# Will this change to a Trainium2 kernel pass its check?

The kernel runs 3 model parts in a row (qwen306, citri, f5) on the 8 cores of one Trainium2 chip. It is written with Tile and Bass and kept as a source tree under src/, which a build step joins into one file. The check builds it, runs it in the instruction-level simulator with the race detector on, and compares the outputs with a reference. The source before the change passes.

## The change

~~~diff
--- a/src/citri/config.py
+++ b/src/citri/config.py
@@ -7,6 +7,6 @@
 B_AT = (74, 72)
 POSITIONS = 640
 EPS = 1e-6
-WARM = {"halo": 7, "gelu": 8, "pool": (2, 4), "gate": (5, 6)}
+WARM = {"halo": 7, "gelu": 8, "down": 2, "pool": (2, 4), "gate": (5, 6)}
 EDGE = 52
 
--- a/src/citri/mix.py
+++ b/src/citri/mix.py
@@ -108,6 +108,7 @@
         for k0 in range(0, HT, 4):
             for i in range(3):
                 down(i, k0, k0 + 4)
+            warm(k, s, WARM["down"] if k0 < 8 else 0, 7)
         for i in range(3, CT):
             m = down(i)
         done = s.pe(m)
--- a/src/qwen306/qkv.py
+++ b/src/qwen306/qkv.py
@@ -16,6 +16,8 @@
         self.ws = {n: k.q[f"ws{n}"] for n, _, _ in QKV}
         self.pe_t, self.ev_t, self.pe_q, self.ev_q, self.roped, self.pe_r, self.ev_r, self.rstd, self.qk, self.ee, self.sums, self.head_r = ({} for _ in range(12))
     def step(self, t):
+        if t == 0:
+            warm(self.k, self.s, WARM_START, 5)
         if t == 1:
             self.project(0, "qk")
         if t < TILES:
@@ -27,6 +29,8 @@
             self.scale_weights()
         if 2 <= t <= TILES:
             self.project(t - 1)
+        if t == 5:
+            self.turn_heads(0)
         if t == 1:
             self.gains()
         if t < TILES:
@@ -37,7 +41,7 @@
             self.rope_tables(t - 2)
         if 3 <= t < TILES + 3:
             self.rotate(t - 3)
-        if t >= 4:
+        if t >= 5:
             self.turn_heads(t - 4)
     def turn_x(self, i):
         nc, q, s = self.k.nc, self.k.q, self.s
~~~

## Review

The change adds warm calls in mix.py and qkv.py and moves turn_heads(0) of qkv.py from the end of step 4 into step 5. This read is to show what the step function of src/qwen306/qkv.py does in order.

~~~text
$ cat -n src/qwen306/qkv.py | sed -n '1,80p'
1	from concourse import mybir
2	from src.common.mm import chain, cols, turn_blocks
3	from src.common.warm import warm
4	from src.qwen306.config import D, EPS, HEAD, KT, SCALE, TILES, WARM_START
5	from src.qwen306.plan import QKV
6	ALU, ACT = mybir.AluOpType, mybir.ActivationFunctionType
7	STEPS = TILES + 4
8	EAGER = 2
9	TURN_X, TURN_HEADS, PROJECT = (0, 7), 1, (2, 3, 4)
10	class Qkv:
11	    def __init__(self, k, s):
12	        self.k, self.s, st = k, s, k.q["stat"]
13	        self.ssx, self.ex, self.rx, self.eex = (st[:, 8 * i : 8 * i + 8] for i in range(4))
14	        self.ssh = st[:, 32:56].rearrange("p (i h) -> p i h", h=3)
15	        self.w, self.scaled = {n: k.stream.use(s, f"w{n}")[0].t for n, _, _ in QKV}, {}
16	        self.ws = {n: k.q[f"ws{n}"] for n, _, _ in QKV}
17	        self.pe_t, self.ev_t, self.pe_q, self.ev_q, self.roped, self.pe_r, self.ev_r, self.rstd, self.qk, self.ee, self.sums, self.head_r = ({} for _ in range(12))
18	    def step(self, t):
19	        if t == 1:
20	            self.project(0, "qk")
21	        if t < TILES:
22	            self.turn_x(t)
23	        if t == 1:
24	            self.project(0, "v")
25	        if t == 0:
26	            self.ones = self.s.dve(self.k.nc.vector.memset(self.k.q["V"][:, :, 128:129], 1.0))
27	            self.scale_weights()
28	        if 2 <= t <= TILES:
29	            self.project(t - 1)
30	        if t == 1:
31	            self.gains()
32	        if t < TILES:
33	            self.row_stats(t)
34	        if 2 <= t < TILES + 2:
35	            self.normed(t - 2)
36	        if t in (2, 3):
37	            self.rope_tables(t - 2)
38	        if 3 <= t < TILES + 3:
39	            self.rotate(t - 3)
40	        if t >= 4:
41	            self.turn_heads(t - 4)
42	    def turn_x(self, i):
43	        nc, q, s = self.k.nc, self.k.q, self.s
44	        bank = self.k.arena.bank16(TURN_X[i % 2])
45	        s.pe.need(self.ev_t.get(i - 2))
46	        self.pe_t[i] = s.pe(turn_blocks(s, bank, [q[f"xin{i}"][:, kk::8] for kk in range(KT)]))
47	        s.dve.need(self.pe_t[i], self.pe_q.get(i - 4))
48	        out = q["xT"][:, i % 4]
49	        if i < EAGER:
50	            self.ev_t[i] = s.dve(nc.vector.tensor_tensor(out=out, in0=bank.rearrange("p (k n) -> p k n", k=KT), in1=q["ga"][:].unsqueeze(2).to_broadcast([128, KT, 128]), op=ALU.mult))
51	        else:
52	            self.ev_t[i] = s.dve(nc.vector.tensor_copy(out.rearrange("p k n -> p (k n)"), bank))
53	        if i == 0:
54	            warm(self.k, s, WARM_START, 5)
55	    def row_stats(self, i):
56	        nc, q, s = self.k.nc, self.k.q, self.s
57	        col = lambda ap: ap[:, i : i + 1]
58	        x, junk, who = q[f"xin{i}"][:], q[f"junkx{i % 2}"][:], (s.act, s.dve)[i % 2]
59	        who.need(self.rstd.get(i - 2))
60	        if i % 2:
61	            a = s.dve(nc.vector.scalar_tensor_tensor(out=junk, in0=x, scalar=1.0, in1=x, op0=ALU.mult, op1=ALU.mult, accum_out=col(self.ssx)))
62	        else:
63	            a = s.act(nc.scalar.activation(junk, x, ACT.Square, accum_out=col(self.ssx)))
64	        s.pool.need(a)
65	        a = s.pool(nc.gpsimd.tensor_scalar(out=col(self.ex), in0=col(self.ssx), scalar1=1.0 / D, scalar2=EPS, op0=ALU.mult, op1=ALU.add))
66	        s.pool.need(a)
67	        self.ee[i] = s.pool(nc.gpsimd.tensor_scalar(out=col(self.eex), in0=col(self.ex), scalar1=EPS, scalar2=None, op0=ALU.mult))
68	        self.rstd[i] = s.pool(nc.gpsimd.tensor_tensor(out=col(self.rx), in0=col(self.ex), in1=self.k.consts.minus_half[:], op=ALU.pow))
69	    def scale_weights(self):
70	        nc, q, s = self.k.nc, self.k.q, self.s
71	        for name, _, n in QKV:
72	            for kk in range(KT):
73	                w, ws, g = cols(self.w[name], kk, n), cols(self.ws[name], kk, n), q["ga"][:, kk : kk + 1]
74	                if name == "v":
75	                    m = s.act(nc.scalar.activation(ws, w, ACT.Copy, scale=g))
76	                else:
77	                    m = s.dve(nc.vector.tensor_scalar(out=ws, in0=w, scalar1=g, scalar2=None, op0=ALU.mult))
78	            self.scaled[name] = m
79	    def gains(self):
80	        k, s, gain = self.k, self.s, self.k.arena.bank(5)[:, 0:256]
~~~

The step of qkv.py runs turn_heads last at t >= 4, so turn_heads(0) would move to t = 5 behind project(4) and before row_stats; a warm on bank argument 5 at lines 53-54 already exists and is repeated. turn_heads waits were not in those lines. Which banks, waits and marks do project, gains, normed, rotate and turn_heads use?

~~~text
$ cat -n src/qwen306/qkv.py | sed -n '79,158p'
79	    def gains(self):
80	        k, s, gain = self.k, self.s, self.k.arena.bank(5)[:, 0:256]
81	        k.consts.turn_rows(s, 0, 6, ())
82	        for j, n in enumerate(("g_qn", "g_kn")):
83	            m = k.nc.tensor.matmul(cols(gain, j), *reversed(k.consts.bias_row(n, 0, 128)), start=True, stop=True)
84	        s.act.need(s.pe(m))
85	        self.gain = s.act(k.nc.scalar.copy(k.q["gain"][:], gain))
86	    def rope_tables(self, kind):
87	        nc, q, s = self.k.nc, self.k.q, self.s
88	        s.dve.need(self.gain)
89	        wide = lambda e: q["gain"][:, 128 * kind + e : 128 * kind + e + 64].unsqueeze(1).to_broadcast([128, 8, 64])
90	        for e in (0, 64):
91	            nc.vector.tensor_tensor(out=q["ropeA"][:, :, kind, e : e + 64], in0=q["cos"][:], in1=wide(e), op=ALU.mult)
92	        nc.vector.scalar_tensor_tensor(out=q["ropeB"][:, :, kind, 0:64], in0=q["sin"][:], scalar=-1.0, in1=wide(64), op0=ALU.mult, op1=ALU.mult)
93	        self.tables = s.dve(nc.vector.tensor_tensor(out=q["ropeB"][:, :, kind, 64:128], in0=q["sin"][:], in1=wide(0), op=ALU.mult))
94	        s.ends_at(self.tables, q["gain"], q["cos"], q["sin"])
95	    def project(self, i, names="qkv"):
96	        nc, q, s = self.k.nc, self.k.q, self.s
97	        acc, r = self.k.arena.bank(PROJECT[i % 3]), self.ssh[:, i, :]
98	        s.pe.need(self.ev_t[i], self.ev_q.get(i - 3))
99	        for name, at, n in QKV:
100	            if name not in names:
101	                continue
102	            s.pe.need(self.scaled[name] if i >= EAGER else None)
103	            w = self.w[name] if i < EAGER else self.ws[name]
104	            m = chain(s, acc[:, at : at + n], [(q["xT"][:, i % 4, kk, :], cols(w, kk, n)) for kk in range(KT)])
105	        if "v" not in names:
106	            return
107	        self.pe_q[i] = s.pe(m)
108	        s.act.need(self.pe_q[i], self.sums.get(i - 2))
109	        for h in range(3):
110	            sums = s.act(nc.scalar.activation(q["junk"][:, i % 2, 128 * h : 128 * h + 128], acc[:, 128 * h : 128 * h + 128], ACT.Square, accum_out=r[:, h : h + 1]))
111	        self.sums[i] = sums
112	        s.pool.need(sums, self.ee.get(i))
113	        m = s.pool(nc.gpsimd.tensor_scalar(out=r, in0=r, scalar1=1.0 / HEAD, scalar2=self.eex[:, i : i + 1], op0=ALU.mult, op1=ALU.add))
114	        s.pool.need(m)
115	        s.pool.need(s.pool(nc.gpsimd.tensor_tensor(out=r, in0=r, in1=self.k.consts.minus_half[:].to_broadcast([128, 3]), op=ALU.pow)))
116	        self.head_r[i] = s.pool(nc.gpsimd.tensor_scalar(out=r[:, 2:3], in0=r[:, 2:3], scalar1=SCALE, scalar2=None, op0=ALU.mult))
117	    def normed(self, i):
118	        nc, q, s = self.k.nc, self.k.q, self.s
119	        acc = self.k.arena.bank(PROJECT[i % 3])
120	        s.act.need(self.head_r[i], self.roped.get(i - 2))
121	        for h in range(3):
122	            cut = slice(128 * h, 128 * h + 128)
123	            self.qk[i] = s.act(nc.scalar.activation(q["qk"][:, i % 2, cut], acc[:, cut], ACT.Identity, scale=self.ssh[:, i, h : h + 1]))
124	        s.act.need(self.rstd[i])
125	        self.ev_q[i] = s.act(nc.scalar.activation(q["V"][:, i, 0:128], acc[:, 384:512], ACT.Identity, scale=self.rx[:, i : i + 1]))
126	    def rotate(self, i):
127	        nc, q, s = self.k.nc, self.k.q, self.s
128	        s.dve.need(self.tables, self.qk[i])
129	        qk, t1, t2, rop = (q[n][:, i % 2, :] for n in ("qk", "t1", "t2", "rop"))
130	        a, b = q["ropeA"][:, i], q["ropeB"][:, i]
131	        for h0, h1, kind in ((0, 2, 0), (2, 3, 1)):
132	            cut = lambda ap, c0, c1: ap.rearrange("p (h e) -> p h e", e=128)[:, h0:h1, c0:c1]
133	            wide = lambda ap, c0, c1: ap[:, kind : kind + 1, c0:c1].to_broadcast([128, h1 - h0, c1 - c0])
134	            nc.vector.tensor_tensor(out=cut(t1, 0, 128), in0=cut(qk, 0, 128), in1=wide(a, 0, 128), op=ALU.mult)
135	            nc.vector.tensor_tensor(out=cut(t2, 0, 64), in0=cut(qk, 64, 128), in1=wide(b, 0, 64), op=ALU.mult)
136	            m = s.dve(nc.vector.tensor_tensor(out=cut(t2, 64, 128), in0=cut(qk, 0, 64), in1=wide(b, 64, 128), op=ALU.mult))
137	        s.dve.need(m, self.pe_r.get(i - 2))
138	        self.roped[i] = s.dve(nc.vector.tensor_tensor(out=rop, in0=t1, in1=t2, op=ALU.add))
139	    def turn_heads(self, i):
140	        nc, q, s = self.k.nc, self.k.q, self.s
141	        bank = self.k.arena.bank16(TURN_HEADS)[:, 0:384]
142	        s.pe.need(self.roped[i], self.ev_r.get(i - 1))
143	        self.pe_r[i] = s.pe(turn_blocks(s, bank, [cols(q["rop"][:, i % 2, :], h) for h in range(3)]))
144	        mover, dst, src = s.act if i > 5 else s.dve, q["qkT"][:, :, 128 * i : 128 * i + 128], bank.rearrange("p (h n) -> p h n", h=3)
145	        mover.need(self.pe_r[i])
146	        self.ev_r[i] = mover(nc.scalar.copy(dst, src) if i > 5 else nc.vector.tensor_copy(dst, src))
147	    def close(self):
148	        q, s = self.k.q, self.s
149	        for name, _, _ in QKV:
150	            self.k.stream.free(s, f"w{name}", self.pe_q[7])
151	            s.ends_at(self.pe_q[7], self.ws[name])
152	        s.ends_at(self.ev_t[7], q["ga"])
153	        s.ends_at(self.ev_q[7], q["stat"])
154	        for i in range(TILES):
155	            s.ends_at(self.roped[i], q[f"xin{i}"])
156	        s.ends_at(self.pe_q[7], q["xT"])
157	        s.ends_at(self.roped[7], *(q[n] for n in ("qk", "ropeA", "ropeB", "t1", "t2", "junk", "junkx0", "junkx1")), self.k.consts.minus_half)
158	        s.ends_at(self.pe_r[7], q["rop"])
~~~

Where are warm and its constants defined and called across src/?

~~~text
$ grep -rnE 'warm|WARM' src
src/citri/mix.py:5:from src.common.warm import warm
src/citri/mix.py:6:from src.citri.config import A_AT, B_AT, C, COLS, CT, EPS, HT, TAPS, WARM
src/citri/mix.py:29:            warm(k, s, WARM["halo"], 4)
src/citri/mix.py:76:        warm(k, s, WARM["gelu"], 7)
src/citri/config.py:10:WARM = {"halo": 7, "gelu": 8, "pool": (2, 4), "gate": (5, 6)}
src/citri/gate.py:6:from src.common.warm import warm
src/citri/gate.py:8:from src.citri.config import COLS, CT, POSITIONS, WARM
src/citri/gate.py:34:        warm(k, s, WARM["pool"][b], 4)
src/citri/gate.py:49:        warm(k, s, WARM["gate"][b], 4)
src/qwen306/config.py:10:WARM = 6
src/qwen306/config.py:11:WARM_START = 4
src/qwen306/qkv.py:3:from src.common.warm import warm
src/qwen306/qkv.py:4:from src.qwen306.config import D, EPS, HEAD, KT, SCALE, TILES, WARM_START
src/qwen306/qkv.py:54:            warm(self.k, s, WARM_START, 5)
src/qwen306/oproj.py:5:from src.common.warm import warm
src/qwen306/oproj.py:6:from src.qwen306.config import KT, OT, WARM
src/qwen306/oproj.py:42:            warm(k, s, WARM, 7)
src/common/norm.py:2:from src.common.warm import warm
src/common/norm.py:18:    warm(k, s, idle, spare)
src/common/warm.py:1:def warm(k, s, n, bank):
src/common/warm.py:3:        cols = k.arena.warm[:]
src/common/warm.py:6:        s.ends_at(s.pe(m), k.arena.warm, k.arena.psum[bank // 2])
src/common/arena.py:14:        self.warm = self.at("warm", [P, 512], BF16, KEEP + 4480)
src/common/consts.py:21:        fills = (self.ident, 0.0), (self.mask, 0.0), (self.ones, 2.0**-10), (self.eps6, 1e-6), (self.minus_half, -0.5), (self.ones32, 1.0), (self.kit.arena.warm, 0.0), (self.rows[2], 0.0)
src/f5/config.py:8:WARM = {"square": 4, "power": 4, "norm": 6, "gather": 8, "turn": 3, "fill": 3, "mix": 16}
src/f5/mlp.py:5:from src.common.warm import warm
src/f5/mlp.py:6:from src.f5.config import EPS, GATE_A, GATE_M, HT, KT, PARTS, SHIFT_M, WARM, WIDE
src/f5/mlp.py:26:    warm(k, s, WARM["mix"], 5)
src/f5/mlp.py:49:    warm(k, s, WARM["square"], 5)
src/f5/attention.py:5:from src.common.warm import warm
src/f5/attention.py:7:from src.f5.config import EPS, KT, QT, SCALE, WARM, source
src/f5/attention.py:21:        wide, m = spread_rstd(k, s, [f["sq"][:, i % 6, :] for i in range(KT)], [sq[i % 6 // 3] for i in range(KT)], 64, 1.0, EPS, 7, f["rs"], f["dg"], WARM["power"], 4)
src/f5/attention.py:22:        warm(k, s, WARM["norm"], 4)
src/f5/attention.py:36:    warm(k, s, WARM["gather"], 5)
src/f5/attention.py:52:        warm(k, s, WARM["turn"], 5)
src/f5/attention.py:63:    warm(k, s, WARM["turn"], 5)
src/f5/attention.py:93:            zero = self.k.arena.warm[:, 0:128]
src/f5/attention.py:95:            s.ends_at(s.pe(nc.tensor.matmul(bank, zero, zero, start=True, stop=True)), self.k.arena.warm)
src/f5/attention.py:147:        warm(k, s, WARM["fill"], 6)
src/f5/attention.py:151:        warm(k, s, WARM["fill"], 6)
~~~

rotate(i) waits on pe_r.get(i-2) at line 137, and the new turn_heads(0) is recorded before rotate(2) of t = 5. Hazards: a warm at t = 0 writing bank 5, warm operand unready, an unwaited bank 7 write in mix.py, and tile orders from ends_at. What does warm write and wait for?

~~~text
$ cat -n src/common/warm.py | sed -n '1,20p'
1	def warm(k, s, n, bank):
2	    if n:
3	        cols = k.arena.warm[:]
4	        for _ in range(n):
5	            m = k.nc.tensor.matmul(k.arena.bank(bank), cols[:, 0:128], cols, start=True, stop=True)
6	        s.ends_at(s.pe(m), k.arena.warm, k.arena.psum[bank // 2])
~~~

warm writes the bank with plain matmuls from arena.warm, without a need of its own, and ends_at names psum[bank // 2]. How does src/citri/mix.py use banks?

~~~text
$ cat -n src/citri/mix.py | sed -n '1,80p'
1	from concourse import mybir
2	from src.common.mm import blocks, chain, cols
3	from src.common.norm import rstd_diagonal, spread
4	from src.common.order import Section
5	from src.common.warm import warm
6	from src.citri.config import A_AT, B_AT, C, COLS, CT, EPS, HT, TAPS, WARM
7	from src.citri.halo import own_columns
8	ALU, ACT, AX = mybir.AluOpType, mybir.ActivationFunctionType, mybir.AxisListType
9	BACK = 1024.0 / C
10	def diagonals(k, s, b, part):
11	    for i in range(10 * part, 10 * part + 10):
12	        m = s.dve(k.nc.vector.tensor_scalar(out=k.t[f"dg{b}"][:, i, :], in0=k.consts.ident[:], scalar1=k.consts.col(f"taps{b}", i), scalar2=None, op0=ALU.mult))
13	    s.ends_at(m, k.t[f"dg{b}"], k.consts.cols[1], k.consts.ident)
14	def sums(k, x):
15	    x.all_gather((k.t["parts"][:], k.t["part"][:], "R p f -> S p R f"))
16	def y_of(k, b, i, n):
17	    at = (COLS[b] + 1) * (i // 3)
18	    return k.arena.bank(i % 3)[:, at : at + n]
19	def block(k, b):
20	    nc, t, c, ar = k.nc, k.t, k.consts, k.arena
21	    n, dg = COLS[b], k.t[f"dg{b}"]
22	    xc = [t[f"xc1{i}"] for i in range(CT)] if b else [t["xc0"][:, i, :] for i in range(CT)]
23	    part = lambda name: t[name][:, :, 0:n]
24	    part3 = lambda bank: bank[:, 0 : 3 * n].rearrange("p (k n) -> p k n", k=3)
25	    tap = c.where[f"taps{b}"][1]
26	    with Section(k, f"citri_mix{b}") as s:
27	        if b == 0:
28	            own = own_columns(k, s)
29	            warm(k, s, WARM["halo"], 4)
30	            s.pe.need(own)
31	        wide = lambda i: c.cols16[:, tap + i : tap + i + 1].to_broadcast([128, 128])
32	        m = chain(s, ar.bank(2)[:, 0:n], [(wide(j * CT + i), xc[i][:, j : j + n]) for i in range(CT) for j in range(TAPS)])
33	        s.act.need(s.pe(m))
34	        m = s.act(nc.scalar.activation(t["mean"][:, 0:n], ar.bank(2)[:, 0:n], ACT.Copy, scale=-1.0 / C))
35	        s.dve.need(m)
36	        s.dve(nc.vector.tensor_copy(t["h"][:, :, n : n + 1], c.span(f"b_a{b}").unsqueeze(2)))
37	        cen, sq, h = [], [], []
38	        gain = c.span(f"g_a{b}").unsqueeze(2).to_broadcast([128, CT, n])
39	        for g in range(2):
40	            u, three = part3(ar.bank(g)), slice(3 * g, 3 * g + 3)
41	            for i in range(3 * g, 3 * g + 3):
42	                m = chain(s, u[:, i - 3 * g, :], [(dg[:, j * CT + i, :], xc[i][:, j : j + n]) for j in range(TAPS)])
43	            conv = s.pe(m)
44	            s.dve.need(conv)
45	            cen.append(s.dve(nc.vector.tensor_tensor(out=part("cen")[:, three, :], in0=u, in1=t["mean"][:, 0:n].unsqueeze(1).to_broadcast([128, 3, n]), op=ALU.add)))
46	            s.act.need(cen[g])
47	            sq.append(s.act(nc.scalar.activation(part("sq")[:, three, :], part("cen")[:, three, :], ACT.Square)))
48	            s.dve.need(cen[g])
49	            h.append(s.dve(nc.vector.tensor_tensor(out=part("h")[:, three, :], in0=part("cen")[:, three, :], in1=gain[:, three, :], op=ALU.mult)))
50	        s.ends_at(cen[1], ar.psum[0])
51	        up = []
52	        items = [k.stream.use(s, f"cup{b}{g}") for g in range(3)]
53	        def project(g, tiles, k0=0, k1=CT):
54	            s.pe.need(items[g][1])
55	            for i in tiles:
56	                pairs = [(cols(blocks(items[g][0].t, CT)[:, kk, :], i), t["h"][:, kk, 0 : n + 1]) for kk in range(k0, k1)]
57	                m = chain(s, cols(ar.bank(4 + g), i, n + 1), pairs, [h[kk // 3] for kk in range(k0, k1)], first=not k0, more=k1 < CT)
58	            return m
59	        for k0 in (0, 3):
60	            for g in range(3):
61	                project(g, (0,), k0, k0 + 3)
62	        rest = rstd_diagonal(k, s, [t["sq"][:, i, :] for i in range(CT)], [sq[i // 3] for i in range(CT)], n, BACK, EPS, 3, t["rs"], t["diag"])
63	        next(rest)
64	        for g in range(2):
65	            up.append(s.pe(project(g, range(1, 4))))
66	        def bias(g):
67	            s.dve.need(up[g])
68	            added = ar.bank(4 + g)[:, 0 : 4 * n + 4].rearrange("p (k n) -> p k n", k=4)[:, :, n]
69	            return s.dve(nc.vector.tensor_tensor(out=t["bias"][:, 4 * g : 4 * g + 4], in0=added, in1=c.span(f"b_up{b}")[:, 4 * g : 4 * g + 4], op=ALU.add))
70	        biased = [bias(0)]
71	        rstd, m = spread(k, s, t["diag"], n, 3, next(rest))
72	        s.dve.need(m)
73	        spreaded = s.dve(nc.vector.tensor_copy(t["rstd"][:, 0:n], rstd))
74	        s.ends_at(spreaded, ar.psum[1])
75	        up.append(s.pe(project(2, range(1, 4))))
76	        warm(k, s, WARM["gelu"], 7)
77	        gelu, summed = [], []
78	        own = [(at, t["sums"][:, e]) for e, at in enumerate((slice(A_AT[b], A_AT[b] + 64), slice(B_AT[b], B_AT[b] + 16)))]
79	        def total(g):
80	            four = slice(4 * g, 4 * g + 4)
~~~

What stands around line 108 of src/citri/mix.py, before and after the inserted warm?

~~~text
$ cat -n src/citri/mix.py | sed -n '80,140p'
80	            four = slice(4 * g, 4 * g + 4)
81	            s.dve.need(gelu[g])
82	            for at, sums in own:
83	                m = s.dve(nc.vector.tensor_reduce(out=sums[:, four], in_=t["hid"][:, four, at], axis=AX.X, op=ALU.add))
84	            s.dve.need(m)
85	            summed.append(s.dve(nc.vector.tensor_tensor(out=t["hid"][:, four, n], in0=own[0][1][:, four], in1=own[1][1][:, four], op=ALU.add)))
86	        for g in range(3):
87	            if g:
88	                biased.append(bias(g))
89	            pre, four = t[f"pre{g % 2}"][:, :, 0:n], lambda ap: ap.unsqueeze(1).to_broadcast([128, 4, n])
90	            s.dve.need(up[g], spreaded, gelu[g - 2] if g > 1 else None)
91	            m = s.dve(nc.vector.tensor_tensor(out=pre, in0=ar.bank(4 + g)[:, 0 : 4 * n + 4].rearrange("p (k n) -> p k n", k=4)[:, :, 0:n], in1=four(t["rstd"][:, 0:n]), op=ALU.mult))
92	            s.ends_at(m, ar.psum[(4 + g) // 2])
93	            s.dve.need(m, biased[g])
94	            m = s.dve(nc.vector.tensor_tensor(out=pre, in0=pre, in1=t["bias"][:, 4 * g : 4 * g + 4].unsqueeze(2).to_broadcast([128, 4, n]), op=ALU.add))
95	            s.act.need(m)
96	            gelu.append(s.act(nc.scalar.activation(t["hid"][:, 4 * g : 4 * g + 4, 0:n], pre, ACT.Gelu_apprx_tanh)))
97	            s.ends_at(gelu[g], t[f"pre{g % 2}"])
98	            if g:
99	                total(g - 1)
100	        s.ends_at(m, t["rstd"], t["bias"])
101	        total(2)
102	        downs = [k.stream.use(s, f"cdown{b}{j}") for j in range(3)]
103	        def down(i, k0=0, k1=HT):
104	            for kk in range(k0, k1, 4):
105	                s.pe.need(summed[kk // 4], downs[kk // 4][1])
106	            pairs = [(cols(blocks(downs[kk // 4][0].t, 4)[:, kk % 4, :], i), t["hid"][:, kk, 0 : n + 1]) for kk in range(k0, k1)]
107	            return chain(s, y_of(k, b, i, n + 1), pairs, first=not k0, more=k1 < HT)
108	        for k0 in range(0, HT, 4):
109	            for i in range(3):
110	                down(i, k0, k0 + 4)
111	        for i in range(3, CT):
112	            m = down(i)
113	        done = s.pe(m)
114	        s.dve.need(done)
115	        for bank, banks in ((ar.psum[0], 2), (ar.psum[1], 1)):
116	            got = bank[:, 0 : 512 * banks].rearrange("p (a n) -> p a n", n=512)[:, :, n :: n + 1][:, :, 0:2]
117	            out = t["part"][:].rearrange("p (h a) -> p a h", h=2)[:, 0:2] if banks == 2 else t["part"][:].rearrange("p (h a) -> p a h", h=2)[:, 2:3]
118	            pooled = s.dve(nc.vector.tensor_copy(out, got))
119	        for j in range(3):
120	            k.stream.free(s, f"cup{b}{j}", up[j])
121	            k.stream.free(s, f"cdown{b}{j}", done)
122	        s.ends_at(conv, *(xc if b else [t["xc0"]]), dg, c.cols16)
123	        s.ends_at(sq[1], t["cen"])
124	        s.ends_at(cen[1], t["mean"])
125	        s.ends_at(up[2], t["h"], t["sq"])
126	        s.ends_at(done, t["hid"])
127	        s.ends_at(pooled, t["part"], t["sums"], *ar.psum)
128	        s.ends_at(h[1], c.cols[1])
129	        s.ends_at(biased[2], c.cols[2])
~~~

In mix.py the new warm stands between pieces of accumulation in banks 0 to 2. How do need, the call and ends_at order instructions in src/common/order.py?

~~~text
$ cat -n src/common/order.py | sed -n '1,80p'
1	from typing import NamedTuple
2	class Mark(NamedTuple):
3	    lane: object
4	    n: int
5	class Lane:
6	    def __init__(self, engine, sem):
7	        self.engine, self.sem, self.n, self.seen = engine, sem, 0, {}
8	    def __call__(self, inst):
9	        inst.then_inc(self.sem, 1)
10	        self.n += 1
11	        return Mark(self, self.n)
12	    def need(self, *marks):
13	        for m in marks:
14	            if m is not None and self.seen.get(m.lane, 0) < m.n:
15	                self.engine.wait_ge(m.lane.sem, m.n)
16	                self.seen[m.lane] = m.n
17	class Section:
18	    def __init__(self, kit, name):
19	        self.kit, self.name, nc = kit, name, kit.nc
20	        self.pe = Lane(nc.tensor, kit.sems["pe"])
21	        self.act = Lane(nc.scalar, kit.sems["act"])
22	        self.dve = Lane(nc.vector, kit.sems["dve"])
23	        self.pool = Lane(nc.gpsimd, kit.sems["pool"])
24	        self.sp = Lane(nc.sync, kit.sems["sp"])
25	        self.dmas, self.ends, self.done = {}, {}, {}
26	    def __enter__(self):
27	        self.guard = self.kit.tc.tile_critical(name=self.name, done=self.done)
28	        self.guard.__enter__()
29	        return self
30	    def dma(self, sem, out, in_, engine=None):
31	        lane = self.dmas.setdefault(id(sem), Lane(None, sem))
32	        (engine or self.kit.nc.sync).dma_start(out=out, in_=in_).then_inc(sem, 16)
33	        lane.n += 16
34	        return Mark(lane, lane.n)
35	    def ends_at(self, mark, *tensors):
36	        for t in tensors:
37	            self.ends[id(t)] = (t, mark)
38	    def __exit__(self, *exc):
39	        if exc[0] is None:
40	            for t, mark in self.ends.values():
41	                self.done.setdefault((mark.lane.sem, mark.n), []).append(t[:])
42	            for lane in (self.pe, self.act, self.dve, self.pool, self.sp, *self.dmas.values()):
43	                if lane.n:
44	                    self.done.setdefault((lane.sem, lane.n), [])
45	        return self.guard.__exit__(*exc)
~~~

ends_at replaces an earlier mark of the same tensor (order.py line 37), so in mix.py line 127 overwrites what warm sets for psum[3], and the DVE line 114 waits for done. The grep showed that consts.py line 21 fills arena.warm. How is the warm operand filled, and what do turn_rows and bias_row do?

~~~text
$ cat -n src/common/consts.py | sed -n '1,80p'
1	from concourse import mybir
2	from src.common.arena import BF16, F32, KEEP, P
3	ALU = mybir.AluOpType
4	FAR = -(2.0**100)
5	class Consts:
6	    def __init__(self, kit):
7	        self.kit, at = kit, kit.arena.at
8	        self.ident = at("ident", [P, P], BF16, KEEP)
9	        self.ones = at("ones", [P, P], BF16, KEEP + 256)
10	        self.mask = at("mask", [P, P], BF16, KEEP + 512)
11	        self.rows = [at(f"rows{i}", [P, P], BF16, KEEP + 768 + 256 * i) for i in range(3)]
12	        self.cols = [at(f"cols{i}", [P, P], F32, KEEP + 1536 + 512 * i) for i in range(3)]
13	        self.eps6 = at("eps6", [P, 1], F32, KEEP + 3072)
14	        self.minus_half = at("minus_half", [P, 1], F32, KEEP + 3104)
15	        self.ident32 = at("ident32", [P, P], F32, KEEP + 3200)
16	        self.ones32 = at("ones32", [P, P], F32, KEEP + 3712)
17	        self.cols16 = at("cols16", [P, P], BF16, KEEP + 4224)
18	        self.where, self.used = {}, [0, 0, 0]
19	    def build(self, s):
20	        nc = self.kit.nc
21	        fills = (self.ident, 0.0), (self.mask, 0.0), (self.ones, 2.0**-10), (self.eps6, 1e-6), (self.minus_half, -0.5), (self.ones32, 1.0), (self.kit.arena.warm, 0.0), (self.rows[2], 0.0)
22	        for t, value in fills:
23	            filled = s.dve(nc.vector.memset(t[:], value))
24	            s.ends_at(filled, t)
25	        s.pool.need(filled)
26	        for t, keep, fill in ((self.ident, ALU.not_equal, 1.0), (self.mask, ALU.is_ge, FAR)):
27	            m = s.pool(nc.gpsimd.affine_select(out=t[:], in_=t[:], pattern=[[-1, P]], compare_op=keep, fill=fill, base=0, channel_multiplier=1))
28	            s.ends_at(m, t)
29	        s.dve.need(m)
30	        s.ends_at(s.dve(nc.vector.tensor_copy(self.ident32[:], self.ident[:])), self.ident32)
31	    def place(self, name, page, n):
32	        self.where[name] = (page, self.used[page], n)
33	        self.used[page] += n
34	        assert self.used[page] <= P, name
35	        return self.where[name]
36	    def load_rows(self, s, sem, vectors, page, engine=None):
37	        mark = None
38	        for name, v in vectors.items():
39	            flat = v[:] if len(v.shape) == 1 else v[:, :].flatten()
40	            width = min(P, flat.shape[0])
41	            _, r, n = self.place(name, page, flat.shape[0] // width)
42	            mark = s.dma(sem, self.rows[page][r : r + n, 0:width], flat.rearrange("(r f) -> r f", f=width), engine)
43	        s.ends_at(mark, self.rows[page])
44	        return mark
45	    def turn_rows(self, s, page, bank, ready):
46	        nc, n = self.kit.nc, self.used[page]
47	        s.pe.need(*ready)
48	        t = self.kit.arena.bank16(bank)[:, 0:n]
49	        done = s.pe(nc.tensor.transpose(t, self.rows[page][0:n, :], self.ident[0:n, 0:n]))
50	        s.dve.need(done)
51	        mark = s.dve(nc.vector.tensor_copy(self.cols[page][:, 0:n], t))
52	        if page == 1:
53	            s.dve.need(mark)
54	            mark = s.dve(nc.vector.tensor_copy(self.cols16[:, 0:n], self.cols[1][:, 0:n]))
55	            s.ends_at(mark, self.cols16)
56	        s.ends_at(mark, self.cols[page], self.rows[page], self.ident, self.kit.arena.psum[bank // 2])
57	        return mark
58	    def col(self, name, i=0):
59	        page, r, _ = self.where[name]
60	        return self.cols[page][:, r + i : r + i + 1]
61	    def span(self, name):
62	        page, r, n = self.where[name]
63	        return self.cols[page][:, r : r + n]
64	    def bias_row(self, name, i, n):
65	        page, r, _ = self.where[name]
66	        rows = self.used[page]
67	        return self.rows[page][0:rows, :], self.ident[0:rows, r + i : r + i + 1].to_broadcast([rows, n])
~~~

A warm at t = 0 becomes the first PE work of the steps in qkv.py. What do the docs say on the entry waits and done= of a critical section?

~~~text
$ grep -rnE 'tile_critical|critical section|done=' docs
(library or docs, not printed)
~~~

The effect of a start=True matmul in bank 7 while banks 0 to 2 hold unfinished accumulation is undecided. What do the docs say on accumulation, start flags and banks?

~~~text
$ grep -rnE 'accumulat.*(bank|start|group)|start=True|zero region' docs
(library or docs, not printed)
~~~

By 02-psum.md, a start=True matmul on TRN2 clears has_written bits, not data, and only in the 2 KiB bank that holds the start of its output, on the 32-partition quadrants it writes. So a warm in bank 7 leaves the open groups of banks 0 to 2. 02-tile.md holds section rules from line 118 on. Which engine waits for which earlier access on entry?

~~~text
$ cat -n docs/trainium-docs/programming-models/02-tile.md | sed -n '116,170p'
(library or docs, not printed)
~~~

With done=, Tile holds an instruction of the body until what came before on its operand tensors is finished, and code after the section, where it depends on how the body used a listed tile, is made to wait for that tile's value (02-tile.md line 153). Readers of rop, roped, pe_r and ev_r decide whether the delay of turn_heads(0) loses a wait. Which lines of the whole of src/ use them?

~~~text
$ grep -rnE 'roped|pe_r\b|ev_r\b|"rop"|qkT|TURN_HEADS' src
src/qwen306/plan.py:17:    "rop": (41472, [P, 2, 384], BF16),
src/qwen306/plan.py:22:    "qkT": (45568, [P, 3, 1024], BF16),
src/qwen306/attention.py:23:            nc.tensor.matmul(acc[:, c0:c1], q["qkT"][:, h, 128 * i : 128 * i + 128], q["qkT"][:, 2, c0:c1], start=True, stop=c1 < n)
src/qwen306/attention.py:30:        keys = x.ev_r[ORDER[u // 2]]
src/qwen306/attention.py:33:        return ar.psum[u % 2], (keys, exp.get(u - 2), exp.get(u - 3), x.ev_r[7], x.ev_q[7], x.ev_q[6])
src/qwen306/attention.py:39:            self.a = a = Attention(k, s, [i + 1 for i in ORDER], q, self.scores, self.collect, self.room, lambda u: u < 2 * EARLY or 7 in x.ev_r, lambda t: t in (3, 5), lambda kt: (x.ev_q[kt], x.ones), lambda: (a.exp[2 * EARLY - 1],))
src/qwen306/attention.py:48:            s.ends_at(a.score[15], q["qkT"], k.consts.mask)
src/qwen306/qkv.py:9:TURN_X, TURN_HEADS, PROJECT = (0, 7), 1, (2, 3, 4)
src/qwen306/qkv.py:17:        self.pe_t, self.ev_t, self.pe_q, self.ev_q, self.roped, self.pe_r, self.ev_r, self.rstd, self.qk, self.ee, self.sums, self.head_r = ({} for _ in range(12))
src/qwen306/qkv.py:120:        s.act.need(self.head_r[i], self.roped.get(i - 2))
src/qwen306/qkv.py:129:        qk, t1, t2, rop = (q[n][:, i % 2, :] for n in ("qk", "t1", "t2", "rop"))
src/qwen306/qkv.py:137:        s.dve.need(m, self.pe_r.get(i - 2))
src/qwen306/qkv.py:138:        self.roped[i] = s.dve(nc.vector.tensor_tensor(out=rop, in0=t1, in1=t2, op=ALU.add))
src/qwen306/qkv.py:141:        bank = self.k.arena.bank16(TURN_HEADS)[:, 0:384]
src/qwen306/qkv.py:142:        s.pe.need(self.roped[i], self.ev_r.get(i - 1))
src/qwen306/qkv.py:143:        self.pe_r[i] = s.pe(turn_blocks(s, bank, [cols(q["rop"][:, i % 2, :], h) for h in range(3)]))
src/qwen306/qkv.py:144:        mover, dst, src = s.act if i > 5 else s.dve, q["qkT"][:, :, 128 * i : 128 * i + 128], bank.rearrange("p (h n) -> p h n", h=3)
src/qwen306/qkv.py:145:        mover.need(self.pe_r[i])
src/qwen306/qkv.py:146:        self.ev_r[i] = mover(nc.scalar.copy(dst, src) if i > 5 else nc.vector.tensor_copy(dst, src))
src/qwen306/qkv.py:155:            s.ends_at(self.roped[i], q[f"xin{i}"])
src/qwen306/qkv.py:157:        s.ends_at(self.roped[7], *(q[n] for n in ("qk", "ropeA", "ropeB", "t1", "t2", "junk", "junkx0", "junkx1")), self.k.consts.minus_half)
src/qwen306/qkv.py:158:        s.ends_at(self.pe_r[7], q["rop"])
src/f5/plan.py:34:    "qkT": (63488, [P, 2, 512], BF16),
src/f5/attention.py:58:        out.append(s.dve(nc.vector.tensor_tensor(out=f["qkT"][:, j, :], in0=f["t1"][:, j, :], in1=f["t2"][:, j, :], op=ALU.add)))
src/f5/attention.py:72:    s.ends_at(out[1], *(f[n] for n in ("t1", "t2", "turn", "cosT", "sinT", "qkT")), ar.psum[2])
src/f5/attention.py:85:            self.score[i, h] = s.pe(nc.tensor.matmul(bank, f["qkT"][rows, 0, 128 * i : 128 * i + 128], f["qkT"][rows, 1, :], start=True, stop=True))
src/f5/attention.py:111:                m = nc.tensor.matmul(cols(banks[h], kt), f["qkT"][rows[h], 1, 128 * kt : 128 * kt + 128], f["qkT"][rows[h], 0, 128 * i : 128 * i + 128], start=False, stop=kt == QT - 1)
src/f5/attention.py:167:        s.ends_at(self.less[last], f["qkT"], f["row"], k.consts.ones)
~~~

Does the changed kernel pass?

## Verdict

1. The change adds warms on bank 7 among the down chains of mix.py, a second warm on bank 5 at t = 0 of qkv.py, and moves turn_heads(0) from t = 4 to t = 5.
2. Bank 7 in mix: the open groups lie in banks 0 to 2 (mix.py 16-18), and on TRN2 start=True clears has_written bits only in the 2 KiB bank of its output's start, on the quadrants it writes (02-psum.md). The DVE wait for done (114) follows the warms on PE, and line 127 lists psum[3] at pooled. Closed.
3. Early warm on bank 5: the fill of arena.warm is listed at its mark (consts.py 21-24), and Tile adds that wait per tensor under done=. gains writes bank 5 at t = 1, behind it on PE. Closed.
4. rop: rotate(2) would overwrite half 0. It runs at t = 5 after the new call, so pe_r.get(0) at line 137 is set. turn_heads(1) follows in the same step and finds ev_r.get(0) at line 142, which guards bank 1. Closed.
5. project(4) now runs before turn_heads(0), with its own needs ev_t[4] and ev_q[1] (line 98). Closed.
6. Deadlock: each need names a mark traced earlier, so no cycle arises inside the section. The rop order weighs most, and it holds.

Forecast: passes.

## The check

~~~text
tile_stack_qwen306_citri_f5.py: 33 modules, 1905 lines
Relative error of output 0 in the simulator: 3.041e-03
Relative error of output 1 in the simulator: 3.580e-03
Relative error of output 2 in the simulator: 4.435e-03
1 passed
~~~

## What the pass rests on

The changed kernel passed with the delayed turn_heads(0). It records pe_r[0] before rotate(2) asks for it at line 137 of the unchanged src/qwen306/qkv.py. What does the check report if turn_heads(0) is traced after rotate(2) in step 5?

The safety of the delayed turn_heads(0) rests on its place before rotate(2) in step 5. There pe_r[0] exists, and DVE waits for it before it writes half 0 of rop. Traced behind rotate(2), pe_r.get(0) is None and need skips it. DVE then writes the half with nothing ordering it against the PE transposes of tile 0, which wait for roped[0] alone. A data race on rop should be reported; without a detector, tile 0 of qkT could hold rows of tile 2.

~~~diff
--- a/src/qwen306/qkv.py
+++ b/src/qwen306/qkv.py
@@ -29,8 +29,6 @@
             self.scale_weights()
         if 2 <= t <= TILES:
             self.project(t - 1)
-        if t == 5:
-            self.turn_heads(0)
         if t == 1:
             self.gains()
         if t < TILES:
@@ -41,6 +39,8 @@
             self.rope_tables(t - 2)
         if 3 <= t < TILES + 3:
             self.rotate(t - 3)
+        if t == 5:
+            self.turn_heads(0)
         if t >= 5:
             self.turn_heads(t - 4)
     def turn_x(self, i):
~~~

The build should succeed and the simulator should stop with a RaceCondition on the q_rop tensor, likely between the DVE tensor_tensor write of rotate(2) and the PE transpose read of turn_heads(0).

~~~text
tile_stack_qwen306_citri_f5.py: 33 modules, 1905 lines
E   concourse.bass_interp.WorkerRaceCondition: Worker process crashed during simulation: 1 (exit code 1), 2 (exit code 1), 3 (exit code 1), 4 (exit code 1), 5 (exit code 1), 6 (exit code 1), 7 (exit code 1), 8 (exit code 1)
E   Worker 1 raised bass_rust.RaceCondition: Single-core race (core 0)
E   WRITE(timed_kernel/q_rop_130) without proper synchronization with prior op READ(timed_kernel/q_rop_130) which is PE instruction #180, but this WRITE is only synchronized with PE instructions through #155.
E   Prior Instruction I-823 :  PE Matmult out=[dt.bfloat16@pair0_set+1024:[[2048, 128], [1, 128]]] in=[dt.bfloat16@timed_kernel/ident_97_set:[[128, 128], [1, 128]], dt.bfloat16@timed_kernel/q_rop_130_set:[[768, 128], [1, 128]]] start_tensor_calc=True stop_tensor_calc=True is_transpose=True tile_size=(128, 128) tile_position=(0, 0)  layer=timed_kernel
E   Current Instruction I-822 : DVE TensorTensor wait:S[lane_dve]>=47 out=[dt.bfloat16@timed_kernel/q_rop_130_set:[[768, 128], [1, 384]]] in=[dt.bfloat16@timed_kernel/q_t1_128_set:[[768, 128], [1, 384]], dt.bfloat16@timed_kernel/q_t2_129_set:[[768, 128], [1, 384]]] op=AluOpType.add  update:S[lane_dve]++1 layer=timed_kernel
E   Prior READ AP: PhysicalAccessPattern(ap=[[768, 128], [1, 128]], offset=0, dtype=dt.bfloat16, dynamic_ap_info=None, memref='timed_kernel/q_rop_130', memsetref='timed_kernel/q_rop_130_set', shape_register=None, bass_ap=None)
E   Current WRITE AP: PhysicalAccessPattern(ap=[[768, 128], [1, 384]], offset=0, dtype=dt.bfloat16, dynamic_ap_info=None, memref='timed_kernel/q_rop_130', memsetref='timed_kernel/q_rop_130_set', shape_register=None, bass_ap=None)
E   Shadow view of prior READ:337
E   Shadow view of current WRITE:308
E   Prior Instruction Traceback:
E     File "test_sim_stack_qwen306_citri_f5.py", line 1161, in test_tile_stack_qwen306_citri_f5
E       _rtest()
E     File "test_sim_stack_qwen306_citri_f5.py", line 867, in test_tile_stack_qwen306_citri_f5
E       _ret = tile_stack_qwen306_citri_f5_kernel(tc, ins, outs)
E     File "src/main.py:12, in tile_stack_qwen306_citri_f5_kernel
E       schedule__run(common_kit__Kit(tc, ins, outs, stack))
E     File "src/schedule.py:31, in schedule__run
E       schedule__qwen(k)
E     File "src/schedule.py:42, in schedule__qwen
E       qwen306_attention__Woven(k).run()
E     File "src/qwen306/attention.py:44, in run
E       x.step(t)
E     File "src/qwen306/qkv.py:43, in step
E       self.turn_heads(0)
E     File "src/qwen306/qkv.py:147, in turn_heads
E       self.pe_r[i] = s.pe(common_mm__turn_blocks(s, bank, [common_mm__cols(q["rop"][:, i % 2, :], h) for h in range(3)]))
E     File "src/common/mm.py:15, in common_mm__turn_blocks
E       m = s.kit.nc.tensor.transpose(bank[0:rows, at : at + width], x, s.kit.consts.ident[0:width, 0:width])
E   Current Instruction Traceback:
E     File "test_sim_stack_qwen306_citri_f5.py", line 1161, in test_tile_stack_qwen306_citri_f5
E       _rtest()
E     File "test_sim_stack_qwen306_citri_f5.py", line 867, in test_tile_stack_qwen306_citri_f5
E       _ret = tile_stack_qwen306_citri_f5_kernel(tc, ins, outs)
E     File "src/main.py:12, in tile_stack_qwen306_citri_f5_kernel
E       schedule__run(common_kit__Kit(tc, ins, outs, stack))
E     File "src/schedule.py:31, in schedule__run
E       schedule__qwen(k)
E     File "src/schedule.py:42, in schedule__qwen
E       qwen306_attention__Woven(k).run()
E     File "src/qwen306/attention.py:44, in run
...
E     File "src/qwen306/qkv.py:142, in rotate
E       self.roped[i] = s.dve(nc.vector.tensor_tensor(out=rop, in0=t1, in1=t2, op=qwen306_qkv__ALU.add))
E   caused by RuntimeError: in instruction I-822: OpDebugInfo(OpDebugInfoData { op_name: None, tensorizer_id: None, filename: Some("tile_stack_qwen306_citri_f5.py"), lineno: Some(1018), bass_funcname: Some("qwen306_qkv__Qkv.rotate"), kernel_name: Some("test_tile_stack_qwen306_citri_f5:timed_kernel"), 
E   (The other workers' errors are in this exception's `raised`, and on stderr.)
1 failed
~~~

## Why

In src/qwen306/qkv.py the changed kernel traces turn_heads(0) in step 5 ahead of rotate(2). Its copy makes DVE wait for pe_r[0], the PE transposes that read half 0 of rop, before rotate(2) writes that half. The need at line 137 names the same mark, which DVE has by then already seen, so it adds no second wait. With turn_heads(0) traced behind rotate(2), neither wait stood before the write, and the run ended in a RaceCondition on q_rop: the write was synchronized with PE only through #155, the prior read was #180. The runs do not isolate the added warms on bank 5 and, in src/citri/mix.py, on bank 7. In these runs the kernel passed with turn_heads(0) traced before rotate(2), and the write of rop raced with it traced after.

Read before the verdict: src/qwen306/qkv.py:1-80, src/qwen306/qkv.py:79-158, src/common/warm.py:1-20, src/citri/mix.py:1-80, src/citri/mix.py:80-140, src/common/order.py:1-80, src/common/consts.py:1-80, docs/trainium-docs/programming-models/02-tile.md:116-170.
